# Will this change to a Trainium2 kernel pass its check?

The kernel runs 3 model parts in a row (gemma270, modernb, openelm) on the 8 cores of one Trainium2 chip. It is written with Tile and Bass and kept as a source tree under src/, which a build step joins into one file. The check builds it, runs it in the instruction-level simulator with the race detector on, and compares the outputs with a reference. The source before the change passes.

## The change

~~~diff
--- a/src/common/acttable.py
+++ b/src/common/acttable.py
@@ -10,6 +10,12 @@
             if self.used:
                 after(self.core, self.load, *self.used)
             self.used = []
+    def enter(self, section, func):
+        self.set = SETS[func.name]
+        self.core.nc.scalar.preload_act_table_set(self.set)
+        if self.used:
+            after(self.core, section, *self.used)
+        self.load, self.used = section, [section]
     def __call__(self, out, in_, func, **kw):
         self.want(func.name)
         done = self.core.nc.scalar.activation(out, in_, func, **kw)
--- a/src/common/arena.py
+++ b/src/common/arena.py
@@ -44,14 +44,15 @@
             self.tiles[name] = self.sbuf.tile([b.parts, *b.shape], b.dtype, name=f"a_{b.name}", tag=f"a_{b.name}", offset=b.offset)
         return self.tiles[name]
     def chunk(self, name, shape, dtype=BF16, parts=P):
+        at, self.at = self.last_chunk = self.next_chunk(shape, dtype)
+        return self.sbuf.tile([parts, *shape], dtype, name=f"w_{name}", tag=f"w_{name}", offset=self.fixed + at)
+    def next_chunk(self, shape, dtype=BF16):
         size = width(dtype)
         for n in shape:
             size *= n
         size = -(-size // 64) * 64
-        if self.at + size > self.ring_bytes:
-            self.at = 0
-        at, self.at = self.at, self.at + size
-        return self.sbuf.tile([parts, *shape], dtype, name=f"w_{name}", tag=f"w_{name}", offset=self.fixed + at)
+        at = self.at if self.at + size <= self.ring_bytes else 0
+        return at, at + size
     def bank(self, first, shape, dtype=F32, parts=P):
         size = width(dtype)
         for n in shape:
--- a/src/common/core.py
+++ b/src/common/core.py
@@ -1,4 +1,5 @@
 from src.common.acttable import ActTable
+from src.common.gated import Gated
 from src.common.warm import Warm
 class Core:
     def __init__(self, tc, ins, outs, arena, scratch):
@@ -9,6 +10,7 @@
         self.columns = {}
         self.act = ActTable(self)
         self.warm = Warm(self)
+        self.gated = Gated(self)
     def tile(self, name):
         return self.arena.tile(name)
     def tmp(self, tag, shape, dtype, bufs=2):
--- /dev/null
+++ b/src/common/gated.py
@@ -0,0 +1,88 @@
+from src.common.hw import ALU, BF16, F32, P
+LAG = 2
+class Step:
+    def __init__(self, tiles, projections, weights, downs, down_weights):
+        self.tiles, self.projections, self.weights, self.downs, self.down_weights = tiles, projections, weights, downs, down_weights
+    def groups(self):
+        sizes = [m for _, m in self.tiles]
+        cuts = [i for i in range(len(sizes)) if i == 0 or sizes[i] != sizes[i - 1]] + [len(sizes)]
+        return [(slice(a, b), sizes[a]) for a, b in zip(cuts, cuts[1:])]
+class Gated:
+    def __init__(self, core):
+        self.core = core
+        self.full, self.scaled, self.active, self.hidden, self.down = (core.tc.alloc_semaphore(f"gated_{k}") for k in ("full", "scaled", "active", "hidden", "down"))
+    def run(self, name, steps, n, banks, hid, func, uses, r=None):
+        core, nc = self.core, self.core.nc
+        most = max(len(s.tiles) for s in steps)
+        ring = [core.arena.bank(b, [most * 2 * n]) for b in banks]
+        acts = [core.tmp("act", [P, most, n], BF16) for _ in range(2)]
+        gates = [core.tmp("gate", [P, most, n], F32) for _ in range(2)] if r is not None else []
+        done = {(self.full, len(steps)): [], (self.active, len(steps)): []}
+        if gates:
+            done[(self.scaled, len(steps))] = []
+        with core.tc.tile_critical(name=name, done=done) as section:
+            core.act.enter(section, func)
+            views = [[self.view(ring[t % len(ring)], s, n, j) for j in range(2)] for t, s in enumerate(steps)]
+            self.project(steps, views, len(ring), done)
+            self.activate(steps, views, gates, acts, func, r is not None)
+            self.multiply(steps, views, gates, acts, hid, r)
+            done[(self.hidden, len(steps))] = [*ring, *acts, *gates]
+            done.setdefault((self.down, len(steps)), []).extend([hid, *uses])
+        return section
+    def view(self, bank, step, n, j):
+        k = len(step.tiles)
+        return bank[:, 0 : k * 2 * n].rearrange("p (f j n) -> p f j n", f=k, j=2)[:, :, j, :]
+    def project(self, steps, views, ring, done):
+        pe = self.core.nc.tensor
+        for t, s in enumerate(steps):
+            if t >= ring:
+                pe.wait_ge(self.hidden, t - ring + 1)
+            for f, (_, m) in enumerate(s.tiles):
+                for j in range(2):
+                    pairs = s.projections[f][j]
+                    for i, (lhsT, rhs) in enumerate(pairs):
+                        mm = pe.matmul(views[t][j][0:m, f, :], lhsT, rhs, start=i == 0, stop=i == len(pairs) - 1)
+            mm.then_inc(self.full, 1)
+            done.setdefault((self.full, t + 1), []).extend(s.weights)
+            if t >= LAG:
+                self.lower(steps, t - LAG, done)
+        for t in range(max(0, len(steps) - LAG), len(steps)):
+            self.lower(steps, t, done)
+    def lower(self, steps, t, done):
+        pe = self.core.nc.tensor
+        pe.wait_ge(self.hidden, t + 1)
+        s, end = steps[t], t == len(steps) - 1
+        for f, triples in enumerate(s.downs):
+            for o, (out, lhsT, rhs) in enumerate(triples):
+                first, stop = t == 0 and f == 0 and o == 0, end and f == len(s.downs) - 1
+                mm = pe.matmul(out, lhsT, rhs, start=first, stop=stop, skip_group_check=True)
+        mm.then_inc(self.down, 1)
+        done.setdefault((self.down, t + 1), []).extend(s.down_weights)
+    def activate(self, steps, views, gates, acts, func, scaled):
+        act = self.core.nc.scalar
+        for t, s in enumerate(steps):
+            act.wait_ge(self.scaled if scaled else self.full, t + 1)
+            if t >= 2:
+                act.wait_ge(self.hidden, t - 1)
+            for cut, m in s.groups():
+                src = gates[t % 2] if scaled else views[t][0]
+                op = act.activation(acts[t % 2][0:m, cut, :], src[0:m, cut, :], func)
+            op.then_inc(self.active, 1)
+    def multiply(self, steps, views, gates, acts, hid, r):
+        v = self.core.nc.vector
+        for t in range(len(steps) + 1):
+            if r is not None and t < len(steps):
+                s = steps[t]
+                v.wait_ge(self.full, t + 1)
+                if t >= 2:
+                    v.wait_ge(self.active, t - 1)
+                k, n = len(s.tiles), views[t][0].shape[2]
+                v.tensor_tensor(gates[t % 2][:, 0:k, :], views[t][0], r[:].unsqueeze(1).to_broadcast([P, k, n]), ALU.mult).then_inc(self.scaled, 1)
+            if t:
+                s = steps[t - 1]
+                v.wait_ge(self.active, t)
+                for cut, m in s.groups():
+                    f = s.tiles[cut.start][0]
+                    op = v.tensor_tensor(hid[0:m, f : f + cut.stop - cut.start, :], acts[(t - 1) % 2][0:m, cut, :], views[t - 1][1][0:m, cut, :], ALU.mult)
+                op.then_inc(self.hidden, 1)
+
--- a/src/common/order.py
+++ b/src/common/order.py
@@ -1,7 +1,8 @@
 from contextlib import ExitStack, contextmanager
 from concourse import mybir
 def ins_of(x):
-    return getattr(x, "ins", x)
+    inner = getattr(x, "ins", x)
+    return x if isinstance(inner, (tuple, list)) else inner
 def after(core, later, *earlier):
     info = mybir.DependencyInfo(mybir.DependencyClass.NoSync, mybir.DependencyReason.DATA)
     for e in earlier:
--- a/src/common/stream.py
+++ b/src/common/stream.py
@@ -1,4 +1,3 @@
-from src.common.order import as_written
 RING = 6
 ROW = 512
 class Stream:
@@ -8,6 +7,7 @@
         self.sems = [core.tc.alloc_semaphore(f"load{i}") for i in range(RING)]
         self.count = 0
         self.held = []
+        self.waiting, self.live = [], {}
     def aside(self, queue, name, tile, pieces):
         sem = self.core.tc.alloc_semaphore(name)
         with self.core.tc.tile_critical(name=name, done={(sem, 16 * len(pieces)): [tile]}):
@@ -26,12 +26,23 @@
                 nc.sync.dma_start(out=dst, in_=src).then_inc(sem, 16)
     def load(self, name, source, shape, parts=128):
         t = self.core.arena.chunk(name, shape, parts=parts)
+        self.live[name] = self.core.arena.last_chunk
         self.into(t, source if isinstance(source, list) else [((slice(0, parts),), source)])
         self.tiles[name] = t
-    def run(self, loads):
-        with as_written(self.core, "SP"):
-            for x in loads:
-                self.into(*x) if len(x) == 2 else self.load(*x)
+    def queue(self, loads):
+        self.waiting += loads
+        self.pump()
+    def release(self, *names):
+        for name in names:
+            del self.live[name]
+        self.pump()
+    def pump(self):
+        while self.waiting and (len(self.waiting[0]) == 2 or self.free(self.waiting[0][2])):
+            x = self.waiting.pop(0)
+            self.into(*x) if len(x) == 2 else self.load(*x)
+    def free(self, shape):
+        lo, hi = self.core.arena.next_chunk(shape)
+        return all(hi <= a or b <= lo for a, b in self.live.values())
     def hold(self, *tiles):
         self.held += tiles
     def __getitem__(self, name):
--- a/src/gemma270/ffn.py
+++ b/src/gemma270/ffn.py
@@ -1,39 +1,23 @@
-from src.common.hw import ACT, ALU, BF16, F32, P
-from src.common.matmul import cols, project
+from src.common.gated import Step
+from src.common.hw import ACT
+from src.common.matmul import cols
 from src.gemma270.config import DIM_TILES, G_M2, HIDDEN_BANKS, HIDDEN_TILES
 from src.gemma270.project import add_normed, output_bank
 class Ffn:
     def __init__(self, core, i, g):
         self.core, self.i, self.g = core, i, g
-        self.acc, self.sums = output_bank(core, g)
-        self.last = self.product = None
-    def add(self, warm=True):
-        add_normed(self.core, self.g, self.acc, self.sums, self.last, G_M2 + 5 * self.i, self.core.tile(f"g{self.i}.eps2{self.g.tag}"), warm)
-    def down(self, f):
-        core, s, n = self.core, f"g{self.i}.", self.g.size
-        hid, w = core.tile(s + "hid" + self.g.tag), core.stream[f"{s}w_down{f // 4}"]
-        for o in range(DIM_TILES):
-            start, stop = f == 0 and o == 0, f == HIDDEN_TILES - 1
-            self.last = core.nc.tensor.matmul(self.acc[:, o, :], w[:, f % 4, cols(o)], hid[:, f, :], start=start, stop=stop, skip_group_check=True)
-    def run(self, first, last):
-        core, s, n, step = self.core, f"g{self.i}.", self.g.size, self.g.hidden_step
-        h, hid, r = (core.tile(s + t + self.g.tag) for t in ("h2", "hid", "r2"))
-        for t in range(first, last, step):
-            ps = core.arena.bank(HIDDEN_BANKS[t // step % 2], [step * 2 * n])[:, 0 : step * 2 * n].rearrange("p (f j n) -> p f j n", f=step, j=2)
-            for f in range(step):
-                c, at = (t + f) // 4, cols((t + f) % 4)
-                project(core, ps[:, f, 0, :], core.stream[f"{s}w_gate{c}"], at, h, DIM_TILES)
-                project(core, ps[:, f, 1, :], core.stream[f"{s}w_up{c}"], at, h, DIM_TILES)
-            a = core.tmp("act", [P, step, n], BF16)
-            gate = core.tmp("gate", [P, step, n], F32)
-            core.nc.vector.tensor_tensor(gate[:], ps[:, :, 0, :], r[:].unsqueeze(1).to_broadcast([P, step, n]), ALU.mult)
-            core.act(a[:], gate[:], ACT.Gelu_apprx_tanh)
-            self.product = core.nc.vector.tensor_tensor(hid[:, t : t + step, :], a[:], ps[:, :, 1, :], ALU.mult)
-            for f in range(t - step, t):
-                if f >= 0:
-                    self.down(f)
-        if last == HIDDEN_TILES:
-            for f in range(HIDDEN_TILES - step, HIDDEN_TILES):
-                self.down(f)
-        return self
+        self.bank, self.acc, self.sums = output_bank(core, g)
+        s, step = f"g{i}.", g.hidden_step
+        h, hid, r = (core.tile(s + t + g.tag) for t in ("h2", "hid", "r2"))
+        steps = [self.step(range(t, t + step), h, hid) for t in range(0, HIDDEN_TILES, step)]
+        self.last = core.gated.run(f"{s}ffn{g.tag}", steps, g.size, HIDDEN_BANKS, hid, ACT.Gelu_apprx_tanh, [h, r, self.bank], r)
+    def step(self, tiles, h, hid):
+        c, s, w = tiles[0] // 4, f"g{self.i}.", self.core.stream
+        gate, up, down = (w[f"{s}w_{kind}{c}"] for kind in ("gate", "up", "down"))
+        projections = [[[(x[:, k, cols(f % 4)], h[:, k, :]) for k in range(DIM_TILES)] for x in (gate, up)] for f in tiles]
+        downs = [[(self.acc[:, o, :], down[:, f % 4, cols(o)], hid[:, f, :]) for o in range(DIM_TILES)] for f in tiles]
+        return Step([(f, 128) for f in tiles], projections, [gate, up], downs, [down])
+    def add(self, **how):
+        plus = self.core.tile(f"g{self.i}.eps2{self.g.tag}")
+        add_normed(self.core, self.g, self.acc, self.sums, self.last, G_M2 + 5 * self.i, plus, **how)
 
--- a/src/gemma270/plan.py
+++ b/src/gemma270/plan.py
@@ -56,4 +56,6 @@
         loads.append((f"{s}w_up{c}", rows_of(w("w_up")[:, cols], 5), [5, 512]))
         loads.append((f"{s}w_down{c}", rows_of(w("w_down")[cols, :], 4), [4, 640]))
     return loads
+def gated_weights(i):
+    return [f"g{i}.w_{kind}{c}" for c in range(4) for kind in ("gate", "up", "down")]
 
--- a/src/gemma270/project.py
+++ b/src/gemma270/project.py
@@ -7,7 +7,7 @@
     n = g.size
     bank = core.arena.bank(g.out_bank, [DIM_TILES * n])
     own = g.sum_bank == g.out_bank
-    return view(bank, DIM_TILES, n), bank[:, DIM_TILES * n : (DIM_TILES + 1) * n] if own else None
+    return bank, view(bank, DIM_TILES, n), bank[:, DIM_TILES * n : (DIM_TILES + 1) * n] if own else None
 def add_normed(core, g, ps, sums, last, first_gain, plus=None, warm=True):
     n, x, v = g.size, core.tile("g.x" + g.tag), core.nc.vector
     shape = [P, DIM_TILES, n]
@@ -23,7 +23,7 @@
 def project_out(core, i, g):
     s, n = f"g{i}.", g.size
     m, w = core.tile(s + "mix" + g.tag), core.stream[s + "w_o"]
-    ps, sums = output_bank(core, g)
+    _, ps, sums = output_bank(core, g)
     for o in range(DIM_TILES):
         last = chain(core, ps[:, o, :], [(w[:, 2 * a + e, cols(o)], m[:, e, a, :]) for a in range(4) for e in range(2)])
     add_normed(core, g, ps, sums, last, G_A2 + 5 * i)
--- a/src/schedule.py
+++ b/src/schedule.py
@@ -46,7 +46,7 @@
     for name, load in (("angles", m_load.loads(core)), ("tables", consts.table_load(core)), ("mine", consts.mine_load(core))):
         stream.aside(nc.gpsimd, name, *load)
     weights = g_plan.weights(core.ins, 0)
-    stream.run([x, weights[0], turn, *weights[1:4]])
+    stream.queue([x, weights[0], turn, *weights[1:]])
     g_load.x_to_columns(core)
     consts.gain_columns(core, gains[0], 0, 18)
     root = 640.0**0.5
@@ -67,23 +67,24 @@
     g_qkv.keys_values(core, 0, A, ex)
     sent, matmul = g_qkv.keys_values(core, 0, B, ex)
     ex.close()
-    core.stream.run([*g_plan.weights(core.ins, 0)[4:], *g_plan.weights(core.ins, 1), keys, *m_plan.weights(core.ins)])
+    core.stream.queue([*g_plan.weights(core.ins, 1), keys, *m_plan.weights(core.ins)])
     g_qkv.tables(core, 0, "q")
     with behind(core, matmul), as_written(core, "PE"):
         _, turned = g_qkv.queries(core, 0, A)
         last = g_qkv.queries(core, 0, B)
+    core.stream.release("g0.w_k", "g0.w_v", "g0.w_q")
     with behind(core, turned, sent):
         g_load.mask(core)
     with behind(core, *last, sent):
         late_gains(core)
     first = first_layer(core)
-    with behind(core, first.last, first.product):
+    with behind(core, first.last):
         late_tables(core)
     second_layer(core, first)
 def first_layer(core):
     g_attend.attend(core, 0, A)
     g_project.project_out(core, 0, A)
-    ffn = Ffn(core, 0, A).run(0, 16)
+    ffn = Ffn(core, 0, A)
     with behind(core, ffn.last):
         g_attend.attend(core, 0, B)
     ffn.add(warm=False)
@@ -91,8 +92,11 @@
     g_qkv.tables(core, 1)
     g_qkv.keys_values(core, 1, A, core.ex)
     g_project.project_out(core, 0, B)
+    core.stream.release("g0.w_o")
     g_qkv.queries(core, 1, A)
-    return Ffn(core, 0, B).run(0, 16)
+    ffn = Ffn(core, 0, B)
+    core.stream.release(*g_plan.gated_weights(0))
+    return ffn
 def second_layer(core, before):
     with behind(core, before.last):
         g_attend.attend(core, 1, A)
@@ -101,14 +105,17 @@
     g_qkv.keys_values(core, 1, B, core.ex)
     core.ex.close()
     g_qkv.queries(core, 1, B)
-    ffn = Ffn(core, 1, A).run(0, 16)
+    core.stream.release("g1.w_k", "g1.w_v", "g1.w_q")
+    ffn = Ffn(core, 1, A)
     with behind(core, ffn.last):
         g_attend.attend(core, 1, B)
     ffn.add(warm=False)
     g_output.finish(core, A)
     g_project.project_out(core, 1, B)
-    ffn = Ffn(core, 1, B).run(0, 16)
-    with behind(core, ffn.product):
+    core.stream.release("g1.w_o")
+    ffn = Ffn(core, 1, B)
+    core.stream.release(*g_plan.gated_weights(1))
+    with behind(core, ffn.last):
         g_output.send(core, A, (4, 5))
     ffn.add()
     g_output.finish(core, B)
@@ -120,18 +127,23 @@
     begin(core)
     gemma(core)
     weights = o_plan.weights(core.ins)
+    core.stream.queue(weights[:3])
     last = m_qkv.qkv(core)
+    core.stream.release("m.w_k", "m.w_v", "m.w_q")
     with behind(core, *last):
         for n in range(5):
             o_cache.key_columns(core, n)
-    core.stream.run(weights[:3])
+    core.stream.release("o.k_past")
     core.stream.hold(core.tile("m.keys"), core.tile("m.vals"))
-    core.stream.run([*o_plan.cache(core)[1:], *weights[3:]])
+    core.stream.queue([*o_plan.cache(core)[1:], *weights[3:]])
     m_attend.attend(core)
     g_output.send(core, B, (0, 1))
     m_project.project_out(core)
+    core.stream.release("m.w_o")
     m_ffn.ffn(core)
+    core.stream.release("m.w_gate", "m.w_up", "m.w_down")
     o_cache.value_rows(core)
+    core.stream.release("o.v_past")
     o_qkv.take(core)
     o_qkv.qkv(core)
     m_output.send(core)
~~~

## Review

The change moves the gemma270 feed-forward layers into critical sections with hand-written semaphores and releases weight chunks by name. Where does src/common/arena.py place the ring chunks and the PSUM banks?

~~~text
$ cat -n src/common/arena.py | sed -n '1,72p'
1	from src.common.hw import BANK_BYTES, BANK_F32, BF16, F32, P, width
2	SBUF_BYTES = 207 * 1024
3	SCRATCH_BYTES = 29 * 1024
4	class Buf:
5	    def __init__(self, name, shape, dtype, first, last, parts=P):
6	        self.name, self.shape, self.dtype, self.first, self.last, self.parts = name, list(shape), dtype, first, last, parts
7	        size = width(dtype)
8	        for n in shape:
9	            size *= n
10	        self.bytes = -(-size // 32) * 32
11	        self.offset = None
12	def lay_out(bufs, stages):
13	    order = {s: i for i, s in enumerate(stages)}
14	    top, done = 0, []
15	    for b in sorted(bufs, key=lambda b: -b.bytes):
16	        lo, hi = order[b.first], order[b.last]
17	        assert lo <= hi, b.name
18	        near = sorted((d for d in done if order[d.first] <= hi and order[d.last] >= lo), key=lambda d: d.offset)
19	        at = 0
20	        for d in near:
21	            if at + b.bytes <= d.offset:
22	                break
23	            at = max(at, d.offset + d.bytes)
24	        b.offset = at
25	        done.append(b)
26	        top = max(top, at + b.bytes)
27	    return top
28	class Arena:
29	    def __init__(self, tc, stack, bufs, stages):
30	        self.bufs = {b.name: b for b in bufs}
31	        assert len(self.bufs) == len(bufs)
32	        self.fixed = lay_out(bufs, stages)
33	        self.ring_bytes = (SBUF_BYTES - SCRATCH_BYTES - self.fixed) // 64 * 64
34	        print("bytes: fixed", self.fixed, "ring", self.ring_bytes)
35	        assert self.ring_bytes > 0
36	        self.sbuf = stack.enter_context(tc.sbuf_pool(name="arena", bufs=1))
37	        self.psum = stack.enter_context(tc.psum_pool(name="banks", bufs=1))
38	        self.at = 0
39	        self.count = 0
40	        self.tiles = {}
41	    def tile(self, name):
42	        if name not in self.tiles:
43	            b = self.bufs[name]
44	            self.tiles[name] = self.sbuf.tile([b.parts, *b.shape], b.dtype, name=f"a_{b.name}", tag=f"a_{b.name}", offset=b.offset)
45	        return self.tiles[name]
46	    def chunk(self, name, shape, dtype=BF16, parts=P):
47	        size = width(dtype)
48	        for n in shape:
49	            size *= n
50	        size = -(-size // 64) * 64
51	        if self.at + size > self.ring_bytes:
52	            self.at = 0
53	        at, self.at = self.at, self.at + size
54	        return self.sbuf.tile([parts, *shape], dtype, name=f"w_{name}", tag=f"w_{name}", offset=self.fixed + at)
55	    def bank(self, first, shape, dtype=F32, parts=P):
56	        size = width(dtype)
57	        for n in shape:
58	            size *= n
59	        banks = -(-size // BANK_BYTES)
60	        assert first + banks <= 8
61	        self.count += 1
62	        whole = self.psum.tile([P, banks * BANK_F32 * 4 // width(dtype)], dtype, name=f"b{first}_{self.count}", tag=f"b{first}_{self.count}", offset=first * BANK_BYTES)
63	        return whole
64	def view(tile, *dims, parts=P, start=0):
65	    n = 1
66	    for d in dims:
67	        n *= d
68	    flat = tile[0:parts, start : start + n]
69	    if len(dims) == 1:
70	        return flat
71	    names = "abcd"[: len(dims)]
72	    return flat.rearrange(f"p ({' '.join(names)}) -> p {' '.join(names)}", **dict(zip(names, dims)))
~~~

Lines 46-54 of arena.py place ring chunks round-robin at fixed plus at. Which order do the loads, the layers and the behind and as_written blocks of src/schedule.py follow before the change?

~~~text
$ cat -n src/schedule.py | sed -n '1,80p'
1	from src.common import consts, core as core_module
2	from src.common.arena import Arena, Buf
3	from src.common.hw import BF16, F32
4	from src.common.order import as_written, behind
5	from src.common.stream import Stream
6	from src.gemma270 import attend as g_attend, config as g_config, load as g_load, output as g_output, plan as g_plan, project as g_project, qkv as g_qkv
7	from src.gemma270.config import A, B
8	from src.gemma270.ffn import Ffn
9	from src.modernb import attend as m_attend, config as m_config, ffn as m_ffn, load as m_load, output as m_output, plan as m_plan, project as m_project, qkv as m_qkv
10	from src.openelm import attend as o_attend, cache as o_cache, config as o_config, ffn as o_ffn, output as o_output, plan as o_plan, project as o_project, qkv as o_qkv
11	STAGES = ["load"] + g_plan.STAGES[:10] + ["late"] + g_plan.STAGES[10:]
12	STAGES += ["o.cache", "m.qkv", "m.att", "m.out", "m.ffn", "o.qkv", "o.att", "o.out", "o.ffn", "end"]
13	def buffers():
14	    shared = [
15	        Buf("tables", [132], F32, "load", "late"),
16	        Buf("gain_rows", [128], BF16, "load", "load", parts=18),
17	        Buf("gain_rows2", [128], BF16, "load", "late", parts=70),
18	        Buf("gains", [88], F32, "load", "end"),
19	        Buf("ident", [128], BF16, "load", "end"),
20	        Buf("ones", [128], BF16, "load", "end"),
21	        Buf("zeros", [512], BF16, "load", "end"),
22	        Buf("head_ones", [128], BF16, "load", "end"),
23	        Buf("turn", [128], BF16, "late", "end"),
24	        Buf("owner", [4], BF16, "late", "end"),
25	        Buf("mine", [8], F32, "load", "end"),
26	        Buf("where", [2], F32, "load", "late"),
27	        Buf("eps", [8], F32, "load", "end"),
28	    ]
29	    return shared + g_plan.buffers() + m_plan.buffers() + o_plan.buffers()
30	def scale_gains(core, parts):
31	    g = core.tile("gains")
32	    for first, count, scale, shift in parts:
33	        consts.affine(core, g[:, first : first + count], g[:, first : first + count], scale, shift)
34	def begin(core):
35	    core.act.want("Exp")
36	    consts.make(core)
37	    g_load.key_positions(core)
38	    m_load.key_positions(core)
39	    x, turn = g_load.loads(core)
40	    stream, nc = core.stream, core.nc
41	    gains = core.tile("gain_rows"), core.tile("gain_rows2")
42	    stream.aside(nc.scalar, "gains", gains[0], consts.gain_pieces(0, g_config.early_gains(core.ins)))
43	    rows = g_config.late_gains(core.ins) + m_config.gain_rows(core.ins) + o_config.gain_rows(core.ins)
44	    stream.aside(nc.scalar, "late_gains", gains[1], consts.gain_pieces(18, rows))
45	    consts.where(core)
46	    for name, load in (("angles", m_load.loads(core)), ("tables", consts.table_load(core)), ("mine", consts.mine_load(core))):
47	        stream.aside(nc.gpsimd, name, *load)
48	    weights = g_plan.weights(core.ins, 0)
49	    stream.run([x, weights[0], turn, *weights[1:4]])
50	    g_load.x_to_columns(core)
51	    consts.gain_columns(core, gains[0], 0, 18)
52	    root = 640.0**0.5
53	    scale_gains(core, [(g_config.G_A, 10, root, root), (g_config.G_KN, 4, 16.0, 0.0)])
54	    g_load.turns_to_columns(core)
55	def late_gains(core):
56	    consts.gain_columns(core, core.tile("gain_rows2"), 18, 88)
57	    root = 640.0**0.5
58	    scale_gains(core, [(g_config.G_A2, 30, root, root), (m_config.G_A, 24, 768.0**0.5, 0.0), (o_config.G_M, 12, 1536.0**0.5, 0.0), (o_config.G_KN, 1, 8.0, 0.0)])
59	def late_tables(core):
60	    consts.unpack_tables(core)
61	    m_load.to_columns(core)
62	    m_load.mask(core)
63	def gemma(core):
64	    keys, _ = o_plan.cache(core)
65	    ex = g_qkv.exchange(core, 0)
66	    g_qkv.tables(core, 0, "k")
67	    g_qkv.keys_values(core, 0, A, ex)
68	    sent, matmul = g_qkv.keys_values(core, 0, B, ex)
69	    ex.close()
70	    core.stream.run([*g_plan.weights(core.ins, 0)[4:], *g_plan.weights(core.ins, 1), keys, *m_plan.weights(core.ins)])
71	    g_qkv.tables(core, 0, "q")
72	    with behind(core, matmul), as_written(core, "PE"):
73	        _, turned = g_qkv.queries(core, 0, A)
74	        last = g_qkv.queries(core, 0, B)
75	    with behind(core, turned, sent):
76	        g_load.mask(core)
77	    with behind(core, *last, sent):
78	        late_gains(core)
79	    first = first_layer(core)
80	    with behind(core, first.last, first.product):
~~~

Lines 49-80 of schedule.py order loads and layers. Hazards so far: ring overlap after release, the lost as_written on the SP queue, and critical sections. What do lines 81-143 of src/schedule.py order next?

~~~text
$ cat -n src/schedule.py | sed -n '80,143p'
80	    with behind(core, first.last, first.product):
81	        late_tables(core)
82	    second_layer(core, first)
83	def first_layer(core):
84	    g_attend.attend(core, 0, A)
85	    g_project.project_out(core, 0, A)
86	    ffn = Ffn(core, 0, A).run(0, 16)
87	    with behind(core, ffn.last):
88	        g_attend.attend(core, 0, B)
89	    ffn.add(warm=False)
90	    core.ex = g_qkv.exchange(core, 1)
91	    g_qkv.tables(core, 1)
92	    g_qkv.keys_values(core, 1, A, core.ex)
93	    g_project.project_out(core, 0, B)
94	    g_qkv.queries(core, 1, A)
95	    return Ffn(core, 0, B).run(0, 16)
96	def second_layer(core, before):
97	    with behind(core, before.last):
98	        g_attend.attend(core, 1, A)
99	    before.add()
100	    g_project.project_out(core, 1, A)
101	    g_qkv.keys_values(core, 1, B, core.ex)
102	    core.ex.close()
103	    g_qkv.queries(core, 1, B)
104	    ffn = Ffn(core, 1, A).run(0, 16)
105	    with behind(core, ffn.last):
106	        g_attend.attend(core, 1, B)
107	    ffn.add(warm=False)
108	    g_output.finish(core, A)
109	    g_project.project_out(core, 1, B)
110	    ffn = Ffn(core, 1, B).run(0, 16)
111	    with behind(core, ffn.product):
112	        g_output.send(core, A, (4, 5))
113	    ffn.add()
114	    g_output.finish(core, B)
115	def run(tc, stack, ins, outs):
116	    arena = Arena(tc, stack, buffers(), STAGES)
117	    scratch = stack.enter_context(tc.sbuf_pool(name="scratch", bufs=2))
118	    core = core_module.Core(tc, ins, outs, arena, scratch)
119	    core.stream = Stream(core)
120	    begin(core)
121	    gemma(core)
122	    weights = o_plan.weights(core.ins)
123	    last = m_qkv.qkv(core)
124	    with behind(core, *last):
125	        for n in range(5):
126	            o_cache.key_columns(core, n)
127	    core.stream.run(weights[:3])
128	    core.stream.hold(core.tile("m.keys"), core.tile("m.vals"))
129	    core.stream.run([*o_plan.cache(core)[1:], *weights[3:]])
130	    m_attend.attend(core)
131	    g_output.send(core, B, (0, 1))
132	    m_project.project_out(core)
133	    m_ffn.ffn(core)
134	    o_cache.value_rows(core)
135	    o_qkv.take(core)
136	    o_qkv.qkv(core)
137	    m_output.send(core)
138	    core.nc.gpsimd.memset(core.tile("o.q")[:], 0.0)
139	    o_qkv.place(core)
140	    o_attend.attend(core)
141	    o_project.project_out(core)
142	    o_ffn.ffn(core)
143	    o_output.finish(core)
~~~

Lines 80-143 show the old layer order and, at lines 127 and 129, two of the four stream runs before the change. A chunk that stays in the waiting list has no tile when a layer asks for it. Which names, shapes and counts does src/gemma270/plan.py give for the loads and buffers?

~~~text
$ cat -n src/gemma270/plan.py | sed -n '1,58p'
1	from src.common.arena import Buf
2	from src.common.hw import BF16, F32, I32
3	from src.common.stream import rows_of
4	from src.gemma270.config import A, DIM_TILES, GROUPS, HIDDEN_TILES, LAYERS, TOKENS
5	STAGES = ["g0.preA", "g0.preB", "g0.attA", "g0.outA", "g0.ffnA", "g0.attB", "g0.postA", "g1.preA", "g0.outB", "g0.ffnB"]
6	STAGES += ["g1.attA", "g1.outA", "g1.preB", "g1.ffnA", "g1.attB", "g1.postA", "g1.outB", "g1.ffnB", "g1.postB"]
7	def buffers():
8	    n = TOKENS
9	    b = [
10	        Buf("g.x_rows", [2, 640], BF16, "load", "load", parts=80),
11	        Buf("g.turn_rows", [2, 2, 128], BF16, "load", "load", parts=80),
12	        Buf("g.cos", [n], F32, "load", "g1.preA"),
13	        Buf("g.sin", [n], F32, "load", "g1.preA"),
14	        Buf("g.key_pos", [256], I32, "load", "g0.preB"),
15	        Buf("g.mask", [256], BF16, "g0.preB", "g1.attB"),
16	        Buf("g.y", [DIM_TILES, n], BF16, "g1.postA", "m.out"),
17	    ]
18	    for g in GROUPS:
19	        b.append(Buf("g.x" + g.tag, [DIM_TILES, g.size], F32, "load", "g1.post" + g.tag))
20	        b.append(Buf("g.y_rows" + g.tag, [2, 640], BF16, "g1.postA", "m.out", parts=g.size // 2))
21	    for i in range(LAYERS):
22	        for kind in ("qc", "qs", "kc", "ks"):
23	            b.append(Buf(f"g{i}.{kind}", [2, n], F32, f"g{i}.preA" if i == 0 else "g0.ffnA", f"g{i}.preB"))
24	        for g in GROUPS:
25	            s, t, m = f"g{i}.", g.tag, g.size
26	            early = "load" if i == 0 else "g0.ffnA"
27	            end = "attB" if g is A else "ffnB"
28	            b += [
29	                Buf(s + "h" + t, [DIM_TILES, m], BF16, s + "pre" + t, s + "pre" + ("B" if i == 0 else t)),
30	                Buf(s + "k" + t, [2, m], BF16, s + "pre" + t, s + "att" + t),
31	                Buf(s + "v" + t, [256], BF16, s + "pre" + t, s + "att" + t, parts=m),
32	                Buf(s + "q" + t, [2, g.blocks, 4, 32], BF16, s + "pre" + t, s + "att" + t),
33	                Buf(s + "qsq" + t, [2, g.blocks, 4, 32], BF16, s + "pre" + t, s + "att" + t),
34	                Buf(s + "rq" + t, [g.blocks], F32, s + "att" + t, s + "att" + t),
35	                Buf(s + "keys" + t, [8, 2, m], BF16, early, s + "attB"),
36	                Buf(s + "vals" + t, [g.key_tiles, 256], BF16, early, s + "attB"),
37	                Buf(s + "mix" + t, [2, 4, m], BF16, s + "att" + t, s + "out" + t),
38	                Buf(s + "h2" + t, [DIM_TILES, m], BF16, s + "out" + t, s + end),
39	                Buf(s + "r2" + t, [m], F32, s + "out" + t, s + end),
40	                Buf(s + "eps2" + t, [m], F32, s + "out" + t, f"g{i}.postA" if g is A else "g1.postB" if i else "g1.preB"),
41	                Buf(s + "hid" + t, [HIDDEN_TILES, m], BF16, s + "ffn" + t, s + end),
42	            ]
43	    return b
44	def weights(ins, i):
45	    w = lambda name: ins[f"gemma270_{name}"][i]
46	    s = f"g{i}."
47	    loads = [
48	        (s + "w_k", rows_of(w("w_k"), 5), [5, 256]),
49	        (s + "w_v", rows_of(w("w_v"), 5), [5, 256]),
50	        (s + "w_q", rows_of(w("w_q"), 5), [5, 1024]),
51	        (s + "w_o", rows_of(w("w_o"), 8), [8, 640]),
52	    ]
53	    for c in range(4):
54	        cols = slice(512 * c, 512 * c + 512)
55	        loads.append((f"{s}w_gate{c}", rows_of(w("w_gate")[:, cols], 5), [5, 512]))
56	        loads.append((f"{s}w_up{c}", rows_of(w("w_up")[:, cols], 5), [5, 512]))
57	        loads.append((f"{s}w_down{c}", rows_of(w("w_down")[cols, :], 4), [4, 640]))
58	    return loads
~~~

The ring size is still open. How does src/common/stream.py issue loads, on which queue, with which semaphores and guards, and how does it look tiles up?

~~~text
$ cat -n src/common/stream.py | sed -n '1,46p'
1	from src.common.order import as_written
2	RING = 6
3	ROW = 512
4	class Stream:
5	    def __init__(self, core):
6	        self.core = core
7	        self.tiles = {}
8	        self.sems = [core.tc.alloc_semaphore(f"load{i}") for i in range(RING)]
9	        self.count = 0
10	        self.held = []
11	    def aside(self, queue, name, tile, pieces):
12	        sem = self.core.tc.alloc_semaphore(name)
13	        with self.core.tc.tile_critical(name=name, done={(sem, 16 * len(pieces)): [tile]}):
14	            for place, src in pieces:
15	                queue.dma_start(out=tile[place], in_=src).then_inc(sem, 16)
16	    def into(self, tile, pieces):
17	        nc = self.core.nc
18	        pieces = [cut for place, src in pieces for cut in short_rows(tile[place], src)]
19	        sem = self.sems[self.count % RING]
20	        self.count += 1
21	        with self.core.tc.tile_critical(name=f"load{self.count}", done={(sem, 16 * len(pieces)): [tile]}):
22	            if self.held:
23	                nc.sync.keepalive_nop([nc.sync.lower_ap(t[:]) for t in self.held])
24	                self.held = []
25	            for dst, src in pieces:
26	                nc.sync.dma_start(out=dst, in_=src).then_inc(sem, 16)
27	    def load(self, name, source, shape, parts=128):
28	        t = self.core.arena.chunk(name, shape, parts=parts)
29	        self.into(t, source if isinstance(source, list) else [((slice(0, parts),), source)])
30	        self.tiles[name] = t
31	    def run(self, loads):
32	        with as_written(self.core, "SP"):
33	            for x in loads:
34	                self.into(*x) if len(x) == 2 else self.load(*x)
35	    def hold(self, *tiles):
36	        self.held += tiles
37	    def __getitem__(self, name):
38	        return self.tiles[name]
39	def short_rows(dst, src):
40	    n = src.shape[-1]
41	    if n < 2 * ROW:
42	        return [(dst, src)]
43	    at = lambda t, c: t[(*[slice(None)] * (len(t.shape) - 1), slice(c, min(c + ROW, n)))]
44	    return [(at(dst, c), at(src, c)) for c in range(0, n, ROW)]
45	def rows_of(ap, tiles):
46	    return ap.rearrange("(k p) n -> p k n", k=tiles)
~~~

Stream lines 16-34 reuse six semaphores, and each load of a run is in a critical section under as_written. Which pages in docs/ describe the done dictionary, the semaphore counts of a section and the ordering around it?

~~~text
$ grep -rnE 'tile_critical|done=|`done`' docs
(library or docs, not printed)
~~~

The grep pointed to docs/trainium-docs/programming-models/02-tile.md, lines 118 to 160. What rules do those lines give on the tiles that each done key must list and on counts from entry?

~~~text
$ cat -n docs/trainium-docs/programming-models/02-tile.md | sed -n '112,172p'
(library or docs, not printed)
~~~

For a section with done=, lines 147-169 say that counts run from the section's entry, that Tile waits for earlier work on tensors a body instruction accesses, and that the kernel must list true values and cover its own instruction order. Hazards inside the section now depend on step sizes and PSUM banks. Which sizes, hidden steps and banks does src/gemma270/config.py set for groups A and B?

~~~text
$ cat -n src/gemma270/config.py | sed -n '1,30p'
1	LAYERS = 2
2	DIM_TILES = 5
3	DIM = 640
4	HEADS = 4
5	HEAD = 256
6	HIDDEN_TILES = 16
7	EPS = 1e-6
8	TOKENS = 160
9	class Group:
10	    def __init__(self, tag, first, size, hidden_step, **banks):
11	        self.tag, self.first, self.size = tag, first, size
12	        self.cols = slice(first, first + size)
13	        self.blocks = size // 32
14	        self.first_block = first // 32
15	        self.key_tiles = size // 16
16	        self.hidden_step = hidden_step
17	        self.score_banks, self.turn_banks, self.mix_bank = banks["scores"], banks["turn"], banks["mix"]
18	        self.out_bank, self.sum_bank, self.query_banks = banks["out"], banks["sums"], banks["queries"]
19	A = Group("A", 0, 64, 4, scores=(4, 5), turn=(0, 1), mix=6, out=3, sums=3, queries=(6,))
20	B = Group("B", 64, 96, 2, scores=(4, 5, 6, 7), turn=(0, 1), mix=2, out=2, sums=1, queries=(6, 2))
21	GROUPS = (A, B)
22	HIDDEN_BANKS = (0, 1)
23	KEY_BANK, VALUE_BANK = 4, 5
24	G_A, G_QN, G_KN, G_A2, G_M, G_M2 = 0, 10, 14, 18, 28, 38
25	def gain_row(ins, name, first, count):
26	    return ins[f"gemma270_{name}"].rearrange("l (k p) -> (l k) p", p=128), first, count, 1
27	def early_gains(ins):
28	    return [gain_row(ins, *x) for x in (("g_a", G_A, 10), ("g_kn", G_KN, 4), ("g_qn", G_QN, 4))]
29	def late_gains(ins):
30	    return [gain_row(ins, *x) for x in (("g_a2", G_A2, 10), ("g_m", G_M, 10), ("g_m2", G_M2, 10))]
~~~

Config lines 19-22 give A 64 columns in 4 steps of 4 tiles, B 96 columns in 8 steps of 2, hidden banks 0 and 1, and B sums in bank 1. Old chunks from arena.py line 54 overlap by offset. Which docs lines say when a tile placed with offset frees its bytes and what a new overlapping tile waits for?

~~~text
$ grep -rnE 'offset=|overlap.*tile|released? .*tile|same `tag`|last use' docs/trainium-docs/programming-models/02-tile.md
(library or docs, not printed)
~~~

Line 48 of 02-tile.md says an overlapping tile's first write waits for the last use of tiles written earlier there. The waiting list then depends on sizes. Which buffers, stages, weight names and shapes does src/modernb/plan.py give?

~~~text
$ cat -n src/modernb/plan.py | sed -n '1,40p'
1	from src.common.arena import Buf
2	from src.common.hw import BF16, F32, I32
3	from src.common.stream import rows_of
4	from src.modernb.config import DIM_TILES, HIDDEN_TILES, TOKENS
5	def buffers():
6	    n = TOKENS
7	    return [
8	        Buf("m.turn_rows", [2, 4, 32], BF16, "late", "late", parts=n),
9	        Buf("m.turn_raw", [2, 32], BF16, "load", "late", parts=n),
10	        Buf("m.cos", [n], F32, "late", "m.qkv"),
11	        Buf("m.sin", [n], F32, "late", "m.qkv"),
12	        Buf("m.key_pos", [512], I32, "load", "late"),
13	        Buf("m.gap", [512], F32, "late", "late"),
14	        Buf("m.mask", [512], BF16, "late", "m.att"),
15	        Buf("m.x", [DIM_TILES, n], BF16, "m.qkv", "m.out"),
16	        Buf("m.x1", [DIM_TILES, n], F32, "m.out", "m.ffn"),
17	        Buf("m.xb", [DIM_TILES, n], BF16, "m.out", "m.out"),
18	        Buf("m.h", [DIM_TILES, n], BF16, "m.qkv", "m.qkv"),
19	        Buf("m.k", [DIM_TILES, n], BF16, "m.qkv", "m.att"),
20	        Buf("m.v", [768], BF16, "m.qkv", "m.att", parts=n),
21	        Buf("m.q", [DIM_TILES, 2, n], BF16, "m.qkv", "m.att"),
22	        Buf("m.keys", [8, DIM_TILES, n], BF16, "g1.ffnB", "m.att"),
23	        Buf("m.vals", [4, 768], BF16, "g1.ffnB", "m.att"),
24	        Buf("m.mix", [DIM_TILES, n], BF16, "m.att", "m.out"),
25	        Buf("m.h2", [DIM_TILES, n], BF16, "m.out", "m.ffn"),
26	        Buf("m.hid", [HIDDEN_TILES, n], BF16, "m.ffn", "m.ffn"),
27	        Buf("m.y", [DIM_TILES, n], BF16, "m.ffn", "end"),
28	        Buf("m.y_rows", [768], BF16, "m.ffn", "end", parts=n),
29	    ]
30	def weights(ins):
31	    w = lambda name: ins[f"modernb_{name}"][:, :]
32	    return [
33	        ("m.w_k", rows_of(w("w_k"), 6), [6, 768]),
34	        ("m.w_v", rows_of(w("w_v"), 6), [6, 768]),
35	        ("m.w_q", rows_of(w("w_q"), 6), [6, 768]),
36	        ("m.w_o", rows_of(w("w_o"), 6), [6, 768]),
37	        ("m.w_gate", rows_of(w("w_gate"), 6), [6, 1152]),
38	        ("m.w_up", rows_of(w("w_up"), 6), [6, 1152]),
39	        ("m.w_down", rows_of(w("w_down"), 9), [9, 768]),
40	    ]
~~~

Lines 33-39 give four modernb chunks of 6*768*2 = 9216 bytes and three of 13824. The ring still lacks openelm. Which buffers, cache and weight shapes does src/openelm/plan.py give, including o.k_past and o.v_past?

~~~text
$ cat -n src/openelm/plan.py | sed -n '1,47p'
1	from src.common import tokens
2	from src.common.arena import Buf
3	from src.common.hw import BF16, F32
4	from src.common.stream import rows_of
5	from src.openelm.config import ALL_SEQS, COUPLES, DIM_TILES, PAST, ROWS, SEQS
6	def buffers():
7	    return [
8	        Buf("o.keys", [COUPLES, PAST + 1], BF16, "o.cache", "o.att"),
9	        Buf("o.vals", [COUPLES, 8, 128], BF16, "m.ffn", "o.att", parts=120),
10	        Buf("o.x", [6, SEQS], F32, "o.qkv", "o.out"),
11	        Buf("o.h", [DIM_TILES, SEQS], BF16, "o.qkv", "o.qkv"),
12	        Buf("o.qk", [8, SEQS], BF16, "o.qkv", "o.att"),
13	        Buf("o.q", [COUPLES * ROWS], BF16, "o.qkv", "o.att"),
14	        Buf("o.v", [256], BF16, "o.qkv", "o.att", parts=SEQS),
15	        Buf("o.p", [PAST + 1], BF16, "o.att", "o.att", parts=ROWS),
16	        Buf("o.pt", [8, ROWS], BF16, "o.att", "o.att", parts=120),
17	        Buf("o.pt_new", [ROWS], BF16, "o.att", "o.att", parts=SEQS),
18	        Buf("o.mix_x", [4, SEQS], BF16, "o.att", "o.out"),
19	        Buf("o.mix_y", [4, SEQS], BF16, "o.att", "o.out", parts=64),
20	        Buf("o.x2", [DIM_TILES * SEQS], F32, "o.out", "o.ffn"),
21	        Buf("o.h2", [DIM_TILES * SEQS], BF16, "o.out", "o.ffn"),
22	        Buf("o.x2_own", [DIM_TILES * ALL_SEQS], F32, "o.out", "o.ffn"),
23	        Buf("o.h2_all", [8, DIM_TILES * SEQS], BF16, "o.out", "o.ffn"),
24	        Buf("o.hid", [4, ALL_SEQS], BF16, "o.ffn", "o.ffn"),
25	        Buf("o.part", [DIM_TILES * ALL_SEQS], BF16, "o.ffn", "end"),
26	        Buf("o.parts", [8, DIM_TILES * ALL_SEQS], BF16, "o.ffn", "end"),
27	        Buf("o.y", [DIM_TILES, ALL_SEQS], BF16, "end", "end"),
28	        Buf("o.y_rows", [1536], BF16, "end", "end", parts=ALL_SEQS),
29	    ]
30	def cache(core):
31	    own = lambda n: tokens.own(core, core.ins[f"openelm_{n}"].rearrange("(c r) k (p j) e -> r p c k (j e)", r=8, j=8))
32	    return [(f"o.{n}", [((slice(0, 120), c), own(n)[:, c]) for c in range(3)], [3, 3, 512], 120) for n in ("k_past", "v_past")]
33	def weights(ins):
34	    w = lambda name: ins[f"openelm_{name}"][:, :]
35	    heads = w("w_o").rearrange("(k g e) n -> k e g n", k=3, g=4)
36	    down = w("w_down")
37	    low, high = slice(0, 64), slice(64, 128)
38	    return [
39	        ("o.w_q", rows_of(w("w_q"), 12), [12, 768]),
40	        ("o.w_k", rows_of(w("w_k"), 12), [12, 192]),
41	        ("o.w_v", rows_of(w("w_v"), 12), [12, 192]),
42	        ("o.w_ox", [((low,), heads[0]), ((high,), heads[1])], [4, 1536]),
43	        ("o.w_oy", [((low,), heads[2])], [4, 1536]),
44	        ("o.w_gate", rows_of(w("w_gate"), 12), [12, 448]),
45	        ("o.w_up", rows_of(w("w_up"), 12), [12, 448]),
46	        ("o.w_down", [((slice(0, 128), slice(0, 3)), rows_of(down[0:384], 3)), ((low, 3), down[384:448])], [4, 1536]),
47	    ]
~~~

The first three openelm weights take 27648 bytes per partition, o.v_past and the other five weights 67584, and o.k_past another 9216. How does src/common/core.py size scratch slots in tmp, so that two act and two gate tiles can be held at once?

~~~text
$ cat -n src/common/core.py | sed -n '1,26p'
1	from src.common.acttable import ActTable
2	from src.common.warm import Warm
3	class Core:
4	    def __init__(self, tc, ins, outs, arena, scratch):
5	        self.tc, self.nc, self.ins, self.outs, self.arena, self.scratch = tc, tc.nc, ins, outs, arena, scratch
6	        self.pid = tc.nc.sync.partition_id()
7	        self.pool_pid = tc.nc.gpsimd.partition_id()
8	        self.gathered = {}
9	        self.columns = {}
10	        self.act = ActTable(self)
11	        self.warm = Warm(self)
12	    def tile(self, name):
13	        return self.arena.tile(name)
14	    def tmp(self, tag, shape, dtype, bufs=2):
15	        return self.scratch.tile(list(shape), dtype, name=tag, tag=tag, bufs=bufs)
16	    def eps(self, value):
17	        if value not in self.columns:
18	            self.columns[value] = len(self.columns)
19	            at = self.columns[value]
20	            self.nc.vector.memset(self.tile("eps")[:, at : at + 1], value)
21	        at = self.columns[value]
22	        return self.tile("eps")[:, at : at + 1]
23	    def gain_block(self, first, tiles, n):
24	        return self.tile("gains")[:, first : first + tiles].unsqueeze(2).to_broadcast([128, tiles, n])
25	    def gain(self, row):
26	        return self.tile("gains")[:, row : row + 1]
~~~

Core lines 14-15 give each tag two slots by default, enough for two act and two gate tiles. ins_of on a section stays open. The ring's size stays open too. What result does the changed kernel give?

## Verdict

1. The change puts each gemma270 feed-forward into one section with five semaphores, and a queued weight chunk that does not fit is loaded once releases have freed its ring bytes. Before, the feed-forwards were ordinary code that Tile ordered, and each stream run traced its loads under as_written for SP.
2. PSUM ring: PE writes bank t%2 at step t after hidden >= t-1, when DVE has multiplied step t-2. DVE reads step t after full >= t+1. Closed.
3. Scratch: DVE rewrites gates after active >= t-1; ACT rewrites acts after hidden >= t-1. core.py lines 14-15 give two slots. Closed.
4. Deadlock in the body: hidden t-1 needs full t, which PE has sent before it waits at step t. Lowering t-2 needs hidden t-1, already met. Closed.
5. Counts: full, scaled, active, hidden and down each rise once a step, on one engine; 02-tile.md line 157 separates sections. Closed.
6. Later code: weights, banks, hid, h2 and r2 are listed at counts that follow their last use. Closed.
7. The heaviest risk is the ring: a load that stays waiting leaves a reader without its chunk. No chunk is missing if each release precedes the readers of what it unblocks, and 02-tile.md line 48 makes overwrites wait. Fixed bytes were not printed, so this is only likely closed.
8. Open: ins_of on a section, and SP order without as_written. Both are likely harmless, so the kernel likely passes.

Forecast: passes.

## The check

~~~text
tile_stack_gemma270_modernb_openelm.py: 44 modules, 1554 lines
Relative error of output 0 in the simulator: 5.274e-03
Relative error of output 1 in the simulator: 6.055e-03
Relative error of output 2 in the simulator: 6.589e-03
1 passed
~~~

## What the pass rests on

The verdict was right: the check printed 1 passed with errors of 5.274e-03, 6.055e-03 and 6.589e-03. It did not show which wait carries the safety. Does the kernel still pass without the PE wait that guards reuse of the two hidden banks in Gated.project?

Tile adds no waits between the instructions of a section, so pe.wait_ge(self.hidden, t - ring + 1) orders the projections of step t behind the DVE multiplication of step t-2 in the same PSUM bank. The wait of lower comes after the projections of its step, so at step t it has covered the multiplication of step t-3 at best. Without the guard, step 2 can write bank 0 while DVE still reads the gate and up values of step 0, and the race detector should report the two accesses.

~~~diff
--- a/src/common/gated.py
+++ b/src/common/gated.py
@@ -36,7 +36,7 @@
         pe = self.core.nc.tensor
         for t, s in enumerate(steps):
             if t >= ring:
-                pe.wait_ge(self.hidden, t - ring + 1)
+                pass
             for f, (_, m) in enumerate(s.tiles):
                 for j in range(2):
                     pairs = s.projections[f][j]
~~~

A data race is likely: the race detector should name a PE matmul of a feed-forward section that writes a hidden bank and a DVE tensor_tensor that reads the same bank, with no order between them.

~~~text
tile_stack_gemma270_modernb_openelm.py: 44 modules, 1554 lines
E   concourse.bass_interp.WorkerRaceCondition: Worker process crashed during simulation: 1 (exit code 1), 2 (exit code 1), 3 (exit code 1), 4 (exit code 1), 5 (exit code 1), 6 (exit code 1), 7 (exit code 1), 8 (exit code 1)
E   Worker 1 raised bass_rust.PsumBankConflict: PSUM bank conflict (core 0): PE WRITE(b0_32_783) and the earlier DVE READ(b0_32_783) both use PSUM bank 0, partitions 0-31, and nothing orders them: the earlier instruction is DVE instruction #80 and engine PE is only synchronized with DVE instructions through #78. Two engines may not access one 2048-byte PSUM bank within the same 32-partition quadrant at the same time, reads included and whether or not their bytes overlap (here partitions 0-127 on DVE and 0-127 on PE): the bank is one single-ported RAM per partition and the hardware does not arbitrate. On trn2 the NEFF runs to completion and NRT reports TRAINIUM_NC_ERROR_TYPE_PSUM_COLLISION (NRT_EXEC_COMPLETED_WITH_ERR, code 1004), a colliding read can return corrupted data and a colliding Activation or DVE write is mostly dropped; measured for every pairing of a PE write, an Activation read or write and a DVE read or write in one block, clean across quadrants and across banks. Order the two with a semaphore wait, or put them on different banks. (neuron-cc's scheduler fences such pairs
E   Prior Instruction I-1047 : DVE TensorTensor wait:S[Activation_88]>=48 out=[dt.float32@gate_787_set:[[256, 128], [1, 256]]] in=[dt.float32@b0_32_783_set:[[512, 128], [128, 4], [1, 64]], dt.float32@a_g0.r2A_766_set:[[64, 128], [0, 4], [1, 64]]] op=AluOpType.mult  update:S[gated_scaled]++1 layer=timed_kernel
E   Current Instruction I-872 :  PE Matmult wait:S[load0]>=48 out=[dt.float32@b0_32_783_set:[[512, 128], [1, 64]]] in=[dt.bfloat16@a_g0.h2A_765_set:[[320, 128], [1, 64]], dt.bfloat16@w_g0.w_gate2_231_set:[[2560, 128], [1, 128]]] start_tensor_calc=True stop_tensor_calc=False tile_size=(128, 128) tile_position=(0, 0)  layer=timed_kernel
E   Prior READ AP: PhysicalAccessPattern(ap=[[512, 128], [128, 4], [1, 64]], offset=0, dtype=dt.float32, dynamic_ap_info=None, memref='b0_32_783', memsetref='b0_32_783_set', shape_register=None, bass_ap=None)
E   Current WRITE AP: PhysicalAccessPattern(ap=[[512, 128], [1, 64]], offset=0, dtype=dt.float32, dynamic_ap_info=None, memref='b0_32_783', memsetref='b0_32_783_set', shape_register=None, bass_ap=None)
E   Prior Instruction Traceback:
E     File "test_sim_stack_gemma270_modernb_openelm.py", line 1161, in test_tile_stack_gemma270_modernb_openelm
E       _rtest()
E     File "test_sim_stack_gemma270_modernb_openelm.py", line 867, in test_tile_stack_gemma270_modernb_openelm
E       _ret = tile_stack_gemma270_modernb_openelm_kernel(tc, ins, outs)
E     File "src/main.py:12, in tile_stack_gemma270_modernb_openelm_kernel
E       schedule__run(tc, stack, ins, outs)
E     File "src/schedule.py:128, in schedule__run
E       schedule__gemma(core)
E     File "src/schedule.py:80, in schedule__gemma
E       first = schedule__first_layer(core)
E     File "src/schedule.py:87, in schedule__first_layer
E       ffn = gemma270_ffn__Ffn(core, 0, gemma270_config__A)
E     File "src/gemma270/ffn.py:13, in __init__
E       self.last = core.gated.run(f"{s}ffn{g.tag}", steps, g.size, gemma270_config__HIDDEN_BANKS, hid, common_hw__ACT.Gelu_apprx_tanh, [h, r, self.bank], r)
E     File "src/common/gated.py:28, in run
E       self.multiply(steps, views, gates, acts, hid, r)
E     File "src/common/gated.py:80, in multiply
E       v.tensor_tensor(gates[t % 2][:, 0:k, :], views[t][0], r[:].unsqueeze(1).to_broadcast([common_hw__P, k, n]), common_hw__ALU.mult).then_inc(self.scaled, 1)
E   Current Instruction Traceback:
E     File "test_sim_stack_gemma270_modernb_openelm.py", line 1161, in test_tile_stack_gemma270_modernb_openelm
E       _rtest()
E     File "test_sim_stack_gemma270_modernb_openelm.py", line 867, in test_tile_stack_gemma270_modernb_openelm
E       _ret = tile_stack_gemma270_modernb_openelm_kernel(tc, ins, outs)
E     File "src/main.py:12, in tile_stack_gemma270_modernb_openelm_kernel
E       schedule__run(tc, stack, ins, outs)
E     File "src/schedule.py:128, in schedule__run
E       schedule__gemma(core)
E     File "src/schedule.py:80, in schedule__gemma
E       first = schedule__first_layer(core)
E     File "src/schedule.py:87, in schedule__first_layer
E       ffn = gemma270_ffn__Ffn(core, 0, gemma270_config__A)
E     File "src/gemma270/ffn.py:13, in __init__
E       self.last = core.gated.run(f"{s}ffn{g.tag}", steps, g.size, gemma270_config__HIDDEN_BANKS, hid, common_hw__ACT.Gelu_apprx_tanh, [h, r, self.bank], r)
...
E       self.project(steps, views, len(ring), done)
E     File "src/common/gated.py:44, in project
E       mm = pe.matmul(views[t][j][0:m, f, :], lhsT, rhs, start=i == 0, stop=i == len(pairs) - 1)
E   (The other workers' errors are in this exception's `raised`, and on stderr.)
1 failed
~~~

## Why

In src/common/gated.py, PE alternates between PSUM banks 0 and 1, and from step 2 it waits on gated_hidden until DVE has multiplied the step two before. With that wait the kernel passed. Without it, Worker 1 raised PsumBankConflict in the first layer's section of group A: a PE matmul with g0.w_gate2, so of step 2, wrote b0_32_783, and nothing ordered it behind the earlier read of that bank by DVE instruction #80, since PE was synchronized with DVE only through #78. The runs do not isolate the other semaphores, the ring releases or the SP order.

In these runs, reuse of a hidden bank held where PE's next write was ordered behind DVE's reads of that bank, and failed where the wait that ordered them was removed.

Read before the verdict: src/common/arena.py:1-72, src/schedule.py:1-80, src/schedule.py:80-143, src/gemma270/plan.py:1-58, src/common/stream.py:1-46, docs/trainium-docs/programming-models/02-tile.md:112-172, src/gemma270/config.py:1-30, src/modernb/plan.py:1-40, src/openelm/plan.py:1-47, src/common/core.py:1-26.
